# Will this change to a Trainium2 kernel pass its check?

The kernel runs 3 model parts in a row (swinl, vae, smol135) on the 8 cores of one Trainium2 chip. It is written with Tile and Bass and kept as a source tree under src/, which a build step joins into one file. The check builds it, runs it in the instruction-level simulator with the race detector on, and compares the outputs with a reference. The source before the change passes.

## The change

~~~diff
--- a/src/schedule.py
+++ b/src/schedule.py
@@ -93,22 +93,33 @@
 def finish(k):
     for _, rank in exchange.arms(k.pool):
         k.pool.wait_ge(k.sem("sent"), mixx.sent(rank) + 6 * 16 + 4 * 8)
-    out.arrived(k)
-    vout.arrived(k)
+def store(tc, *pairs):
+    tc.no_sync_barrier()
+    for arm in tc.SwitchCoreId([mybir.EngineType.SP], n=128):
+        if arm.logical % 8 == 0:
+            for out, src in pairs:
+                tc.nc.sync.dma_start(out, src)
+    tc.no_sync_barrier()
+FIRST_ONLY = {f"smol.{n}" for n in ("i2", "sign", "cosin")}
+FIRST_TOO = FIRST_ONLY | {
+    f"smol.{n}" for n in ("kc", "vc", "w_qk", "w_v", "w_o", "w_gu", "w_dn", "onesf", "maskL", "maskR", "diag", "sel", "rot", "xo", "q2")
+}
+SECOND_TOO = {"vae.y1", "vae.identf", "vae.junk", "ident", "vecs", "mhalf"}
 def run(tc, ins, outs):
     k = Ctx(tc, ins, outs)
-    nc = tc.nc
-    stage0 = nc.dram_tensor("y0_stage", [1280, 768], BF)
-    stage1 = nc.dram_tensor("y1_stage", [768, 512], BF)
-    with tc.tile_critical():
+    stage0 = tc.nc.dram_tensor("y0_stage", [1280, 768], BF)
+    stage1 = tc.nc.dram_tensor("y1_stage", [768, 512], BF)
+    first = [ap for name, ap in k.t.items() if not name.startswith("smol.") or name in FIRST_TOO] + k.bank
+    second = [ap for name, ap in k.t.items() if name.startswith("smol.") and name not in FIRST_ONLY or name in SECOND_TOO] + k.bank
+    with tc.tile_critical(done={(k.sem("vout.y1_act"), 1): first, (k.sem("vout.y1_dve"), 1): first}):
         load(k)
         swinl(k)
         vae(k, stage0, stage1)
+        out.arrived(k)
+    store(tc, (outs[0][:, :], stage0[:, :]))
+    with tc.tile_critical(done={(k.sem("y2.act"), 1): second, (k.sem("y2.dve"), 1): second}):
         smol135(k)
         finish(k)
-    for arm in tc.SwitchCoreId([mybir.EngineType.SP], n=128):
-        if arm.logical % 8 == 0:
-            nc.sync.dma_start(outs[2][:, :], k.t["smol.y2"][:16])
-            nc.sync.dma_start(outs[1][:, :], stage1[:, :])
-            nc.sync.dma_start(outs[0][:, :], stage0[:, :])
+        vout.arrived(k)
+    store(tc, (outs[1][:, :], stage1[:, :]), (outs[2][:, :], k.t["smol.y2"][:16]))
 
--- a/src/smol135/ffn.py
+++ b/src/smol135/ffn.py
@@ -91,7 +91,7 @@
         exchange.send_all(k, [exchange.transfer(arm, 0, engines, [(rows, part)], k.sem("y2.in"))], k.sem("sent"))
 def total(k):
     t = k.t
-    ident, x4T, y2 = t["vae.identf"], t["smol.x4T"], t["smol.y2"][: c.TOK]
+    ident, x4T, y2, part = t["vae.identf"], t["smol.x4T"], t["smol.y2"][: c.TOK], t["smol.part"][: c.TOK]
     for _, rank in exchange.arms(k.pe):
         if rank:
             continue
@@ -111,9 +111,11 @@
     for _, rank in exchange.arms(k.act):
         if rank == 0:
             k.act.wait_ge(k.sem("y2.pe"), 1)
-            k.act.copy(y2[:, : c.HALF], k.bank[c.B_OUT[0]][: c.TOK, : c.HALF])
+        src = k.bank[c.B_OUT[0]][: c.TOK, : c.HALF] if rank == 0 else part[:, : c.HALF]
+        k.act.copy(y2[:, : c.HALF], src).then_inc(k.sem("y2.act"), 1)
     for _, rank in exchange.arms(k.dve):
         if rank == 0:
             k.dve.wait_ge(k.sem("y2.pe"), 2)
-            k.dve.tensor_copy(y2[:, c.HALF :], k.bank[c.B_OUT[1]][: c.TOK, : c.HALF])
+        src = k.bank[c.B_OUT[1]][: c.TOK, : c.HALF] if rank == 0 else part[:, c.HALF :]
+        k.dve.tensor_copy(y2[:, c.HALF :], src).then_inc(k.sem("y2.dve"), 1)
 
--- a/src/smol135/mix.py
+++ b/src/smol135/mix.py
@@ -7,8 +7,6 @@
     p = t["smol.p"].rearrange("p (n r) -> p n r", r=c.ROWS)
     out = k.bank[c.B_MIX][: c.ROWS, : 6 * c.HD]
     k.pe.wait_ge(*landed(k, c.L_V))
-    k.pe.wait_ge(k.sem("vout.y1_act"), 1)
-    k.pe.wait_ge(k.sem("vout.y1_dve"), 1)
     for n in range(c.NT):
         k.pe.wait_ge(k.sem("scores.p"), 1 if n < 12 else 2)
         k.pe.matmul(out, p[:, n], t["smol.vc"][:, :, n], start=n == 0, stop=False)
--- a/src/smol135/plan.py
+++ b/src/smol135/plan.py
@@ -44,7 +44,6 @@
         ("smol.x4T", [5, 16], F32, "sgather", "end"),
         ("smol.xg4", [5, 16], BF, "sffn", "sffn"),
         ("smol.sq4", [5, 16], F32, "sffn", "sffn"),
-        ("smol.ss4", [16], F32, "sffn", "sffn"),
         ("smol.rs4", [16], F32, "sffn", "sffn"),
         ("smol.gate", [2, 16], F32, "sffn", "sffn"),
         ("smol.up", [2, 16], F32, "sffn", "sffn"),
--- a/src/smol135/qkv.py
+++ b/src/smol135/qkv.py
@@ -11,7 +11,6 @@
     bank = k.bank16[c.B_X][:, : 4 * c.TOK].rearrange("p (k n) -> p k n", k=4)
     k.pe.wait_ge(k.sem("vattn.out"), 1)
     for kt in range(4):
-        k.pe.wait_ge(k.sem("vout.y1_act" if kt < 2 else "vout.y1_dve"), 1)
         last = k.pe.transpose(bank[:, kt], t["vae.y1"][rows, 128 * kt : 128 * (kt + 1)], t["ident"][rows, rows])
     last.then_inc(k.sem("sqkv.x"), 1)
     k.dve.wait_ge(k.sem("sqkv.x"), 1)
~~~

## Review

The diff moves out.arrived and vout.arrived, splits one critical block into two with done lists, removes smol.ss4 from plan.py and copies smol.part on ranks other than 0 in src/smol135/ffn.py. The question is what total does around its hunk, and who writes smol.part and uses ss4 in that file.

~~~text
$ cat -n src/smol135/ffn.py | sed -n '1,80p'
1	from src.common import exchange
2	from src.common.consts import vec
3	from src.common.dt import ACT, ALU, AX
4	from src.common.stream import landed
5	from src.smol135 import config as c
6	from src.smol135.qkv import rsqrt
7	def project(k):
8	    t = k.t
9	    mixT, x4T, rows = t["smol.mixT"], t["smol.x4T"], t["smol.mixrows"][: c.TOK]
10	    bank = k.bank16[c.B_MT][:, : 5 * c.TOK].rearrange("p (k n) -> p k n", k=5)
11	    k.pe.wait_ge(k.sem("smix.in"), 16)
12	    k.pe.wait_ge(k.sem("sqkv.q2"), 2)
13	    k.pe.wait_ge(k.sem("sqkv.q2_act"), 2)
14	    at = 0
15	    for kt, n in enumerate(c.KT):
16	        last = k.pe.transpose(bank[:n, kt], rows[:, at : at + n], t["ident"][: c.TOK, : c.TOK])
17	        at += n
18	    last.then_inc(k.sem("sffn.turned"), 1)
19	    k.dve.wait_ge(k.sem("sffn.turned"), 1)
20	    k.dve.tensor_copy(mixT[:, :4], bank[:, :4]).then_inc(k.sem("sffn.mixT"), 1)
21	    k.dve.tensor_copy(mixT[:64, 4], bank[:64, 4]).then_inc(k.sem("sffn.mixT"), 1)
22	    out = k.bank[c.B_O][:, : 5 * c.TOK].rearrange("p (k n) -> p k n", k=5)
23	    k.pe.wait_ge(*landed(k, c.L_O))
24	    k.pe.wait_ge(k.sem("sffn.mixT"), 2)
25	    for m, size in enumerate(c.KT):
26	        for kt, n in enumerate(c.KT):
27	            last = k.pe.matmul(
28	                out[:size, m], t["smol.w_o"][:n, kt, 128 * m : 128 * m + size], mixT[:n, kt], start=m == kt == 0, stop=kt == 4, skip_group_check=True,
29	            )
30	    last.then_inc(k.sem("sffn.o"), 1)
31	    k.dve.wait_ge(k.sem("sffn.o"), 1)
32	    k.dve.tensor_tensor(x4T[:, :4], out[:, :4], t["smol.x3T"][:, :4], ALU.add).then_inc(k.sem("sffn.x4"), 1)
33	    k.dve.tensor_tensor(x4T[:64, 4], out[:64, 4], t["smol.x3T"][:64, 4], ALU.add).then_inc(k.sem("sffn.x4"), 1)
34	def norm(k):
35	    t, s = k.t, k.sem("sffn.dve")
36	    x4T, xg, sq = t["smol.x4T"], t["smol.xg4"], t["smol.sq4"]
37	    k.dve.wait_ge(k.sem("sffn.x4"), 2)
38	    gain = vec(k, "smol135_g_m", 0, 5).unsqueeze(2)
39	    k.dve.tensor_tensor(xg[:, :4], x4T[:, :4], gain[:, :4].to_broadcast([128, 4, c.TOK]), ALU.mult).then_inc(s, 1)
40	    k.dve.tensor_tensor(xg[:64, 4], x4T[:64, 4], gain[:64, 4].to_broadcast([64, c.TOK]), ALU.mult).then_inc(s, 1)
41	    k.dve.tensor_tensor(sq[:, :4], x4T[:, :4], x4T[:, :4], ALU.mult).then_inc(s, 1)
42	    k.dve.tensor_tensor(sq[:64, 4], x4T[:64, 4], x4T[:64, 4], ALU.mult).then_inc(s, 1)
43	    k.pe.wait_ge(s, 4)
44	    out = k.bank[c.B_MS2][:, : c.TOK]
45	    for kt, n in enumerate(c.KT):
46	        last = k.pe.matmul(out, t["smol.onesf"][:n], sq[:n, kt], start=kt == 0, stop=kt == 4)
47	    last.then_inc(k.sem("sffn.ms"), 1)
48	    rsqrt(k, t["smol.rs4"], out, "sffn.ms", "sffn.mean", "sffn.rs")
49	def hidden(k):
50	    t, s = k.t, k.sem("sffn.dve")
51	    gate, up, act, hid = (t[f"smol.{n}"][: c.HID] for n in ("gate", "up", "act", "hid"))
52	    out = k.bank[c.B_GU][: c.HID, : 4 * c.TOK].rearrange("p (m n) -> p m n", m=4)
53	    k.pe.wait_ge(*landed(k, c.L_GU))
54	    k.pe.wait_ge(s, 2)
55	    for m in range(4):
56	        for kt, n in enumerate(c.KT):
57	            last = k.pe.matmul(
58	                out[:, m], t["smol.w_gu"][:n, kt, c.HID * m : c.HID * (m + 1)], t["smol.xg4"][:n, kt], start=m == kt == 0, stop=kt == 4, skip_group_check=True,
59	            )
60	    last.then_inc(k.sem("sffn.gu"), 1)
61	    rs = t["smol.rs4"][: c.HID].unsqueeze(1).to_broadcast([c.HID, 2, c.TOK])
62	    k.dve.wait_ge(k.sem("sffn.gu"), 1)
63	    k.dve.wait_ge(k.sem("sffn.rs"), 1)
64	    k.dve.tensor_tensor(gate, out[:, 0:2], rs, ALU.mult).then_inc(s, 1)
65	    k.dve.tensor_tensor(up, out[:, 2:4], rs, ALU.mult).then_inc(s, 1)
66	    k.act.wait_ge(s, 5)
67	    k.act.activation(act, gate, ACT.Silu).then_inc(k.sem("sffn.act"), 1)
68	    k.dve.wait_ge(k.sem("sffn.act"), 1)
69	    k.dve.wait_ge(s, 6)
70	    k.dve.tensor_tensor(hid, act, up, ALU.mult).then_inc(s, 1)
71	def down(k):
72	    t = k.t
73	    part = t["smol.part"][: c.TOK]
74	    k.pe.wait_ge(*landed(k, c.L_DN))
75	    k.pe.wait_ge(k.sem("sffn.dve"), 7)
76	    k.pe.wait_ge(k.sem("scores.p"), 2)
77	    for half in (0, 1):
78	        cols = slice(c.HALF * half, c.HALF * (half + 1))
79	        for m in (0, 1):
80	            last = k.pe.matmul(k.bank[c.B_DN[half]][: c.TOK, : c.HALF], t["smol.hid"][: c.HID, m], t["smol.w_dn"][: c.HID, m, cols], start=m == 0, stop=m == 1)
~~~

Lines 73 to 80 bind smol.part to part, and the smol.ss4 name does not appear in lines 1 to 80. The writers of smol.part and the body of total were not shown, since the output ends at line 80. Which engine writes each half of part, and does anything order those writes with the new copies in total?

~~~text
$ cat -n src/smol135/ffn.py | sed -n '81,122p'
81	        last.then_inc(k.sem("sffn.down"), 1)
82	    k.act.wait_ge(k.sem("sffn.down"), 1)
83	    k.act.copy(part[:, : c.HALF], k.bank[c.B_DN[0]][: c.TOK, : c.HALF]).then_inc(k.sem("sffn.part"), 1)
84	    k.dve.wait_ge(k.sem("sffn.down"), 2)
85	    k.dve.tensor_copy(part[:, c.HALF :], k.bank[c.B_DN[1]][: c.TOK, : c.HALF]).then_inc(k.sem("sffn.part_dve"), 1)
86	    for arm, rank in exchange.arms(k.pool):
87	        engines = exchange.take(list(range(16)), rank, 0, 8)
88	        rows = t["smol.parts"][c.TOK * rank : c.TOK * (rank + 1)]
89	        k.pool.wait_ge(k.sem("sffn.part"), 1)
90	        k.pool.wait_ge(k.sem("sffn.part_dve"), 1)
91	        exchange.send_all(k, [exchange.transfer(arm, 0, engines, [(rows, part)], k.sem("y2.in"))], k.sem("sent"))
92	def total(k):
93	    t = k.t
94	    ident, x4T, y2 = t["vae.identf"], t["smol.x4T"], t["smol.y2"][: c.TOK]
95	    for _, rank in exchange.arms(k.pe):
96	        if rank:
97	            continue
98	        k.pe.wait_ge(k.sem("smix.dve"), 5)
99	        for half in (0, 1):
100	            first = True
101	            for kt, n in enumerate(c.KT):
102	                lo, hi = max(128 * kt, c.HALF * half), min(128 * kt + n, c.HALF * (half + 1))
103	                if lo < hi:
104	                    out = k.bank[c.B_OUT[half]][: c.TOK, lo - c.HALF * half : hi - c.HALF * half]
105	                    k.pe.matmul(out, x4T[:n, kt], ident[:n, lo - 128 * kt : hi - 128 * kt], start=first, stop=False, skip_group_check=True)
106	                    first = False
107	        k.pe.wait_ge(k.sem("y2.in"), 8 * 8)
108	        for half in (0, 1):
109	            cols = slice(c.HALF * half, c.HALF * (half + 1))
110	            k.pe.matmul(k.bank[c.B_OUT[half]][: c.TOK, : c.HALF], t["smol.sel"], t["smol.parts"][:, cols], start=False, stop=True, skip_group_check=True).then_inc(k.sem("y2.pe"), 1)
111	    for _, rank in exchange.arms(k.act):
112	        if rank == 0:
113	            k.act.wait_ge(k.sem("y2.pe"), 1)
114	            k.act.copy(y2[:, : c.HALF], k.bank[c.B_OUT[0]][: c.TOK, : c.HALF])
115	    for _, rank in exchange.arms(k.dve):
116	        if rank == 0:
117	            k.dve.wait_ge(k.sem("y2.pe"), 2)
118	            k.dve.tensor_copy(y2[:, c.HALF :], k.bank[c.B_OUT[1]][: c.TOK, : c.HALF])
~~~

Line 83 has ACT write the left half of part and line 85 has DVE write the right half; the new rank 1 to 7 copies of part in total carry no wait on sffn.part or sffn.part_dve. Lines 32 to 37 and 65 to 69 show DVE waiting on its own increments. What do the docs say of two accesses on one engine without a semaphore?

~~~text
$ grep -rnE 'same engine|same-engine|own engine|pipelin|race detector|in order|program order' docs
(library or docs, not printed)
~~~

The grep points to docs/trainium-docs/engines/02-vector-engine.md lines 313 to 354, where a DVE drain is said not to make an unwaited read after write on one engine safe, and held instructions are described. Does that page excuse any such pair, as the ones at src/smol135/ffn.py lines 83 and 85 with the new copies?

~~~text
$ cat -n docs/trainium-docs/engines/02-vector-engine.md | sed -n '313,356p'
(library or docs, not printed)
~~~

The page reports stale reads between two consecutive DVE operations without a semaphore, measured on trn2 under the default ordering mode, and leaves that semaphore to the author in raw Bass. It covers Vector mainly. What does src/schedule.py place between down and total on ACT and DVE, and where do out.arrived and vout.arrived stand?

~~~text
$ cat -n src/schedule.py | sed -n '40,115p'
40	    wo.run(k)
41	    ln2.statistics(k)
42	    query.turn_weights(k)
43	    ln2.turn(k)
44	    up.run(k)
45	    conv.preload(k, ACT.Silu)
46	    down.matmuls(k, 0, 0, 0, 24)
47	    down.evacuate(k, 0, 0)
48	def vae(k, stage0, stage1):
49	    down.matmuls(k, 0, 1, 0, 8)
50	    hand.transposes(k)
51	    hand.exchange_edges(k)
52	    down.matmuls(k, 0, 1, 8, 24)
53	    down.evacuate(k, 0, 1)
54	    hand.edges(k)
55	    out.send(k, stage0, 0)
56	    down.matmuls(k, 1, 0, 0, 12)
57	    conv.first_norm(k)
58	    down.matmuls(k, 1, 0, 12, 18)
59	    conv.first(k)
60	    conv.exchange_stats(k)
61	    down.matmuls(k, 1, 0, 18, 24)
62	    down.evacuate(k, 1, 0)
63	    down.matmuls(k, 1, 1, 0, 24)
64	    down.evacuate(k, 1, 1)
65	    conv.second_norm(k)
66	    out.send(k, stage0, 1)
67	    conv.second(k)
68	    conv.residual(k)
69	    prep.rotation(k)
70	    for chunk in range(9):
71	        prep.turn_keys(k, chunk, chunk % 2, (k.sem("x2.dve"), 3))
72	    query.rows_of_x2(k)
73	    query.norm(k)
74	    query.project(k)
75	    attend.run(k)
76	    vout.run(k)
77	    vout.send(k, stage1)
78	def smol135(k):
79	    smol_qkv.tokens(k)
80	    smol_qkv.norm(k)
81	    smol_qkv.project(k)
82	    smol_qkv.rotate(k)
83	    scores.matmuls(k)
84	    smol_qkv.values(k)
85	    scores.softmax(k)
86	    mix.matmuls(k)
87	    conv.preload(k, ACT.Silu)
88	    ffn.project(k)
89	    ffn.norm(k)
90	    ffn.hidden(k)
91	    ffn.down(k)
92	    ffn.total(k)
93	def finish(k):
94	    for _, rank in exchange.arms(k.pool):
95	        k.pool.wait_ge(k.sem("sent"), mixx.sent(rank) + 6 * 16 + 4 * 8)
96	    out.arrived(k)
97	    vout.arrived(k)
98	def run(tc, ins, outs):
99	    k = Ctx(tc, ins, outs)
100	    nc = tc.nc
101	    stage0 = nc.dram_tensor("y0_stage", [1280, 768], BF)
102	    stage1 = nc.dram_tensor("y1_stage", [768, 512], BF)
103	    with tc.tile_critical():
104	        load(k)
105	        swinl(k)
106	        vae(k, stage0, stage1)
107	        smol135(k)
108	        finish(k)
109	    for arm in tc.SwitchCoreId([mybir.EngineType.SP], n=128):
110	        if arm.logical % 8 == 0:
111	            nc.sync.dma_start(outs[2][:, :], k.t["smol.y2"][:16])
112	            nc.sync.dma_start(outs[1][:, :], stage1[:, :])
113	            nc.sync.dma_start(outs[0][:, :], stage0[:, :])
~~~

Lines 91 and 92 of src/schedule.py run ffn.total directly after ffn.down, so nothing on ACT or DVE there waits on sffn.part or sffn.part_dve. Lines 96 and 97 hold out.arrived and vout.arrived, which the diff moves. Does the race detector in lib/concourse treat same-engine accesses as ordered, and what does done do in tile_critical?

~~~text
$ grep -rnE 'def tile_critical|\bdone\b.*(critical|sem|tile)|same.engine|def no_sync_barrier|[Rr]ace.?[Dd]etector|relaxed_order' lib/concourse
(library or docs, not printed)
~~~

The grep points to lib/concourse/tile_rust.pyi line 849 for tile_critical and lib/concourse/race_detector.pyi line 112 for the RaceDetector class; same-engine order was not shown. What do lines 824 to 900 of the first file say of done, the counts it requires, and what no_sync_barrier orders?

~~~text
$ cat -n lib/concourse/tile_rust.pyi | sed -n '822,900p'
(library or docs, not printed)
~~~

Line 854 types done as a map from a semaphore handle and a count to a list of AP, and lines 822 to 824 show that no_sync_barrier carries no waits, but its full meaning is not shown. What do the docs say of done, and of reads after writes on one engine inside tile_critical?

~~~text
$ grep -rnE 'done=|`done`|[Ss]ame-engine (RAW|read|dep|haz)|no_sync_barrier|race detector (also|reports|flags|knows|checks|counts)' docs
(library or docs, not printed)
~~~

The grep points to docs/trainium-docs/programming-models/02-tile.md lines 118 to 179, where a critical body is raw Bass and Tile puts no waits between its instructions, even on one engine, and done has numbered rules. What do lines 116 to 180 say decides the waits on later sections?

~~~text
$ cat -n docs/trainium-docs/programming-models/02-tile.md | sed -n '116,180p'
(library or docs, not printed)
~~~

Page lines 118 and 169 leave ordering inside a body to the kernel, even within one engine; line 161 stops the build where Tile can tell that a count falls short, and line 163 where listed non-tile memory overlaps a pool or a tensor other than an alias of it. The open hazards are the copies of part, the count of each listed semaphore, a user of smol.ss4, and listed tensors that share bytes. Where does src name these semaphores and place these tiles?

~~~text
$ grep -rnE 'smol\.ss4|ss4|vout\.y1_act|vout\.y1_dve|"y2\.(act|dve)|smol\.part"|"sffn\.part|smol\.y2"|alloc_sbuf_tensor|alloc_psum|self\.bank|def arms|def arrived' src
src/swinl/out.py:10:def arrived(k):
src/vae/vout.py:49:    k.act.copy(y1[: c.Q, :256], k.bank[c.B_RES[0]][: c.Q, :256]).then_inc(k.sem("vout.y1_act"), 1)
src/vae/vout.py:51:    k.dve.tensor_copy(y1[: c.Q, 256:], k.bank[c.B_RES[1]][: c.Q, :256]).then_inc(k.sem("vout.y1_dve"), 1)
src/vae/vout.py:57:        k.pool.wait_ge(k.sem("vout.y1_act"), 1)
src/vae/vout.py:58:        k.pool.wait_ge(k.sem("vout.y1_dve"), 1)
src/vae/vout.py:60:def arrived(k):
src/schedule.py:111:            nc.sync.dma_start(outs[2][:, :], k.t["smol.y2"][:16])
src/common/ctx.py:8:        self.bank, self.bank16 = banks.place(nc)
src/common/arena.py:25:    nc.alloc_sbuf_tensor("arena", [128, SIZE // 4], list(BYTES)[1])
src/common/arena.py:28:        handle = nc.alloc_sbuf_tensor_at(name.replace(".", "_"), [128, *free], dt, offset=base + at)
src/common/banks.py:4:    wide = [nc.alloc_psum_tensor(f"bank{b}", [128, 512], F32) for b in range(BANKS)]
src/common/exchange.py:8:def arms(engine):
src/smol135/mix.py:10:    k.pe.wait_ge(k.sem("vout.y1_act"), 1)
src/smol135/mix.py:11:    k.pe.wait_ge(k.sem("vout.y1_dve"), 1)
src/smol135/plan.py:47:        ("smol.ss4", [16], F32, "sffn", "sffn"),
src/smol135/plan.py:53:        ("smol.part", [576], F32, "sffn", "end"),
src/smol135/plan.py:54:        ("smol.y2", [576], BF, "sffn", "end"),
src/smol135/ffn.py:73:    part = t["smol.part"][: c.TOK]
src/smol135/ffn.py:83:    k.act.copy(part[:, : c.HALF], k.bank[c.B_DN[0]][: c.TOK, : c.HALF]).then_inc(k.sem("sffn.part"), 1)
src/smol135/ffn.py:85:    k.dve.tensor_copy(part[:, c.HALF :], k.bank[c.B_DN[1]][: c.TOK, : c.HALF]).then_inc(k.sem("sffn.part_dve"), 1)
src/smol135/ffn.py:89:        k.pool.wait_ge(k.sem("sffn.part"), 1)
src/smol135/ffn.py:90:        k.pool.wait_ge(k.sem("sffn.part_dve"), 1)
src/smol135/ffn.py:94:    ident, x4T, y2 = t["vae.identf"], t["smol.x4T"], t["smol.y2"][: c.TOK]
src/smol135/qkv.py:14:        k.pe.wait_ge(k.sem("vout.y1_act" if kt < 2 else "vout.y1_dve"), 1)
~~~

No line in src other than src/smol135/plan.py line 47 names smol.ss4, and vout.y1_act and vout.y1_dve each have one increment, at src/vae/vout.py lines 49 and 51. src/common/arena.py lines 25 and 28 place both an arena and tensors at offsets in it. Could line 163 of the page refuse those listed tensors, as bytes shared with the arena?

~~~text
$ cat -n src/common/arena.py | sed -n '1,45p'
1	from math import prod
2	from src.common import stages
3	from src.common.dt import BYTES
4	from src.smol135 import plan as smol135
5	from src.swinl import plan as swinl
6	from src.vae import plan as vae
7	SIZE = 208_000
8	def tensors():
9	    return [*swinl.TENSORS, *vae.TENSORS, *smol135.TENSORS]
10	def check(plan):
11	    spans = []
12	    for name, at, free, dt, first, last in plan:
13	        size = prod(free) * BYTES[dt]
14	        assert at % 32 == 0 and at + size <= SIZE, (name, at, size)
15	        a, b = stages.ORDER.index(first), stages.ORDER.index(last)
16	        assert a <= b, name
17	        for other, at2, end2, a2, b2 in spans:
18	            apart = at + size <= at2 or end2 <= at or b < a2 or b2 < a
19	            assert apart, f"{name} and {other} share bytes while both are in use"
20	        spans.append((name, at, at + size, a, b))
21	def place(nc):
22	    plan = tensors()
23	    check(plan)
24	    base = (nc.sbuf_base + 31) // 32 * 32
25	    nc.alloc_sbuf_tensor("arena", [128, SIZE // 4], list(BYTES)[1])
26	    out = {}
27	    for name, at, free, dt, _, _ in plan:
28	        handle = nc.alloc_sbuf_tensor_at(name.replace(".", "_"), [128, *free], dt, offset=base + at)
29	        out[name] = handle[:]
30	    return out
~~~

Those lines place each tensor of the three plans by alloc_sbuf_tensor_at inside one arena and line 19 asserts that live spans stay apart; they do not settle whether the page's line 163 counts the arena. The copies of part weigh more. Does lib/concourse/race_detector.pyi, found earlier at line 112, say how accesses of one engine are ordered?

~~~text
$ grep -rnE 'engine|order|happens|complet|drain|retire' lib/concourse/race_detector.pyi
(library or docs, not printed)
~~~

The stub lines do not say how accesses of one engine are ordered; docs lines 325 and 118 are the basis: the first speaks of a semaphore written by hand, the second says that Tile puts no waits between the instructions of a critical body. Still open: the arena and line 163 of the page, the done lists against later users, and the arrived bodies. Does the check report a race on smol.part?

## Verdict

1. The change splits one critical section in two with done lists, drops waits on vout.y1_act and vout.y1_dve, removes smol.ss4, and makes ranks other than 0 copy smol.part into smol.y2 so that y2.act and y2.dve count there.
2. smol.ss4: the grep over src shows it only at plan.py:47, so its removal breaks no reader.
3. Counts: vout.y1_act and vout.y1_dve each have one increment (vout.py:49, 51), matching the listed 1. By the Tile page an instruction of a later body waits for the listed value of a tile on whose earlier use it depends, likely covering the dropped PE waits.
4. smol.part: ACT writes its left half at ffn.py:83, DVE its right half at ffn.py:85. Before, its user in src was the send at lines 86 to 91, behind Pool waits on sffn.part and sffn.part_dve (lines 89, 90).
5. Now, on ranks other than 0, ACT and DVE read those halves in their next copies: schedule.py:91-92 runs total directly after down, and the y2.pe waits stay under rank == 0. Those engines wait for neither semaphore. The Tile page says that Tile puts no waits between the instructions of a critical body, even on one engine, and the Vector page reports stale reads on trn2, under the default ordering mode, between consecutive DVE operations without a semaphore. This weighs most and likely fires as a data race.
6. Open: whether the arena causes a refusal, whether the done lists are complete, and the two arrived bodies. They weigh less.

Forecast: data race.

## The check

~~~text
tile_stack_swinl_vae_smol135.py: 42 modules, 1874 lines
E   concourse.bass_interp.WorkerRaceCondition: Worker process crashed during simulation: 2 (exit code 1), 3 (exit code 1), 4 (exit code 1), 5 (exit code 1), 6 (exit code 1), 7 (exit code 1), 8 (exit code 1)
E   Worker 2 raised bass_rust.RaceCondition: Single-core race (core 1)
E   READ(timed_kernel/smol_part_221) without proper synchronization with prior op WRITE(timed_kernel/smol_part_221) which is Activation instruction #143, but this READ is only synchronized with Activation instructions through #142.
E   Prior Instruction I-23707 : ACT TensorCopy wait:S[sffn_down]>=1 out=[dt.float32@timed_kernel/smol_part_221_set:[[576, 16], [1, 288]]] in=[dt.float32@bank6_set:[[512, 16], [1, 288]]]  update:S[sffn_part]++1 layer=timed_kernel
E   Current Instruction I-26927 : ACT TensorCopy out=[dt.bfloat16@timed_kernel/smol_y2_222_set:[[576, 16], [1, 288]]] in=[dt.float32@timed_kernel/smol_part_221_set:[[576, 16], [1, 288]]]  update:S[y2_act]++1 layer=timed_kernel
E   Prior WRITE AP: PhysicalAccessPattern(ap=[[576, 16], [1, 288]], offset=0, dtype=dt.float32, dynamic_ap_info=None, memref='timed_kernel/smol_part_221', memsetref='timed_kernel/smol_part_221_set', shape_register=None, bass_ap=None)
E   Current READ AP: PhysicalAccessPattern(ap=[[576, 16], [1, 288]], offset=0, dtype=dt.float32, dynamic_ap_info=None, memref='timed_kernel/smol_part_221', memsetref='timed_kernel/smol_part_221_set', shape_register=None, bass_ap=None)
E   Shadow view of prior WRITE:1971
E   Shadow view of current READ:1971
E   Prior Instruction Traceback:
E     File "test_sim_stack_swinl_vae_smol135.py", line 1161, in test_tile_stack_swinl_vae_smol135
E       _rtest()
E     File "test_sim_stack_swinl_vae_smol135.py", line 867, in test_tile_stack_swinl_vae_smol135
E       _ret = tile_stack_swinl_vae_smol135_kernel(tc, ins, outs)
E     File "src/main.py:16, in tile_stack_swinl_vae_smol135_kernel
E       schedule__run(tc, ins, outs)
E     File "src/schedule.py:121, in schedule__run
E       schedule__smol135(k)
E     File "src/schedule.py:91, in schedule__smol135
E       smol135_ffn__down(k)
E     File "src/smol135/ffn.py:83, in smol135_ffn__down
E       k.act.copy(part[:, : smol135_config__HALF], k.bank[smol135_config__B_DN[0]][: smol135_config__TOK, : smol135_config__HALF]).then_inc(k.sem("sffn.part"), 1)
E   Current Instruction Traceback:
E     File "test_sim_stack_swinl_vae_smol135.py", line 1161, in test_tile_stack_swinl_vae_smol135
E       _rtest()
E     File "test_sim_stack_swinl_vae_smol135.py", line 867, in test_tile_stack_swinl_vae_smol135
E       _ret = tile_stack_swinl_vae_smol135_kernel(tc, ins, outs)
E     File "src/main.py:16, in tile_stack_swinl_vae_smol135_kernel
E       schedule__run(tc, ins, outs)
E     File "src/schedule.py:121, in schedule__run
E       schedule__smol135(k)
E     File "src/schedule.py:92, in schedule__smol135
E       smol135_ffn__total(k)
E     File "src/smol135/ffn.py:115, in smol135_ffn__total
E       k.act.copy(y2[:, : smol135_config__HALF], src).then_inc(k.sem("y2.act"), 1)
E   caused by RuntimeError: in instruction I-26927: OpDebugInfo(OpDebugInfoData { op_name: None, tensorizer_id: None, filename: Some("tile_stack_swinl_vae_smol135.py"), lineno: Some(621), bass_funcname: Some("smol135_ffn__total"), kernel_name: Some("test_tile_stack_swinl_vae_smol135:timed_kernel"), 
E   (The other workers' errors are in this exception's `raised`, and on stderr.)
1 failed
~~~

## Finding the cause

The check did report the race: on core 1 ACT reads smol.part at src/smol135/ffn.py line 115 with only ACT instructions through 142 known finished, and the write of line 83 is 143. What do the lines of down and total now hold, and where would a wait on sffn.part and sffn.part_dve belong?

~~~text
$ cat -n src/smol135/ffn.py | sed -n '82,122p'
82	    k.act.wait_ge(k.sem("sffn.down"), 1)
83	    k.act.copy(part[:, : c.HALF], k.bank[c.B_DN[0]][: c.TOK, : c.HALF]).then_inc(k.sem("sffn.part"), 1)
84	    k.dve.wait_ge(k.sem("sffn.down"), 2)
85	    k.dve.tensor_copy(part[:, c.HALF :], k.bank[c.B_DN[1]][: c.TOK, : c.HALF]).then_inc(k.sem("sffn.part_dve"), 1)
86	    for arm, rank in exchange.arms(k.pool):
87	        engines = exchange.take(list(range(16)), rank, 0, 8)
88	        rows = t["smol.parts"][c.TOK * rank : c.TOK * (rank + 1)]
89	        k.pool.wait_ge(k.sem("sffn.part"), 1)
90	        k.pool.wait_ge(k.sem("sffn.part_dve"), 1)
91	        exchange.send_all(k, [exchange.transfer(arm, 0, engines, [(rows, part)], k.sem("y2.in"))], k.sem("sent"))
92	def total(k):
93	    t = k.t
94	    ident, x4T, y2, part = t["vae.identf"], t["smol.x4T"], t["smol.y2"][: c.TOK], t["smol.part"][: c.TOK]
95	    for _, rank in exchange.arms(k.pe):
96	        if rank:
97	            continue
98	        k.pe.wait_ge(k.sem("smix.dve"), 5)
99	        for half in (0, 1):
100	            first = True
101	            for kt, n in enumerate(c.KT):
102	                lo, hi = max(128 * kt, c.HALF * half), min(128 * kt + n, c.HALF * (half + 1))
103	                if lo < hi:
104	                    out = k.bank[c.B_OUT[half]][: c.TOK, lo - c.HALF * half : hi - c.HALF * half]
105	                    k.pe.matmul(out, x4T[:n, kt], ident[:n, lo - 128 * kt : hi - 128 * kt], start=first, stop=False, skip_group_check=True)
106	                    first = False
107	        k.pe.wait_ge(k.sem("y2.in"), 8 * 8)
108	        for half in (0, 1):
109	            cols = slice(c.HALF * half, c.HALF * (half + 1))
110	            k.pe.matmul(k.bank[c.B_OUT[half]][: c.TOK, : c.HALF], t["smol.sel"], t["smol.parts"][:, cols], start=False, stop=True, skip_group_check=True).then_inc(k.sem("y2.pe"), 1)
111	    for _, rank in exchange.arms(k.act):
112	        if rank == 0:
113	            k.act.wait_ge(k.sem("y2.pe"), 1)
114	        src = k.bank[c.B_OUT[0]][: c.TOK, : c.HALF] if rank == 0 else part[:, : c.HALF]
115	        k.act.copy(y2[:, : c.HALF], src).then_inc(k.sem("y2.act"), 1)
116	    for _, rank in exchange.arms(k.dve):
117	        if rank == 0:
118	            k.dve.wait_ge(k.sem("y2.pe"), 2)
119	        src = k.bank[c.B_OUT[1]][: c.TOK, : c.HALF] if rank == 0 else part[:, c.HALF :]
120	        k.dve.tensor_copy(y2[:, c.HALF :], src).then_inc(k.sem("y2.dve"), 1)
~~~

The message named ACT and src/smol135/ffn.py line 83 against line 115, and said that the other workers' errors are kept elsewhere. Which races, with which tiles and engines, do the lines of check.log name for the other workers, and does any of them concern the DVE half of smol.part?

~~~text
$ grep -rnE 'RaceCondition|without proper sync|[Ww]arning|Worker [0-9]+ raised' check.log
34:bass_rust.RaceCondition: Single-core race (core 1)
94:bass_rust.RaceCondition: Single-core race (core 7)
154:bass_rust.RaceCondition: Single-core race (core 2)
214:bass_rust.RaceCondition: Single-core race (core 3)
274:bass_rust.RaceCondition: Single-core race (core 5)
334:bass_rust.RaceCondition: Single-core race (core 4)
394:bass_rust.RaceCondition: Single-core race (core 6)
450:E   concourse.bass_interp.WorkerRaceCondition: Worker process crashed during simulation: 2 (exit code 1), 3 (exit code 1), 4 (exit code 1), 5 (exit code 1), 6 (exit code 1), 7 (exit code 1), 8 (exit code 1)
451:E   Worker 2 raised bass_rust.RaceCondition: Single-core race (core 1)
452:E   READ(timed_kernel/smol_part_221) without proper synchronization with prior op WRITE(timed_kernel/smol_part_221) which is Activation instruction #143, but this READ is only synchronized with Activation instructions through #142.
~~~

check.log shows a single-core race on each of cores 1 to 7, and the printed lines give the read of smol.part against Activation instruction 143 for core 1 alone; no printed line names the DVE half. Lines 116 to 120 give DVE the same form, with no wait on sffn.part_dve. Does a wait on each engine's own increment, on ranks other than 0, let the check pass?

The message names a single-core race on smol.part on core 1, and check.log lists a single-core race on each of cores 1 to 7; on core 1, ACT writes its left half at src/smol135/ffn.py line 83 and reads it at line 115. The reader knows ACT instructions finished through 142 and the write is 143. The change made the ranks other than 0 copy smol.part into smol.y2 (lines 114 and 115) so that y2.act reaches 1 there, but kept the wait under rank == 0 at line 113, for y2.pe. Tile puts no wait between two instructions of a critical body, even on one engine, and leaves their order to the kernel. The write increments sffn.part, which Pool waits for at line 89, while ACT does not. Lines 119 and 120 have the same gap on DVE, whose write at line 85 increments sffn.part_dve; no printed message names that half yet.

~~~diff
--- a/src/smol135/ffn.py
+++ b/src/smol135/ffn.py
@@ -111,11 +111,15 @@
     for _, rank in exchange.arms(k.act):
         if rank == 0:
             k.act.wait_ge(k.sem("y2.pe"), 1)
+        else:
+            k.act.wait_ge(k.sem("sffn.part"), 1)
         src = k.bank[c.B_OUT[0]][: c.TOK, : c.HALF] if rank == 0 else part[:, : c.HALF]
         k.act.copy(y2[:, : c.HALF], src).then_inc(k.sem("y2.act"), 1)
     for _, rank in exchange.arms(k.dve):
         if rank == 0:
             k.dve.wait_ge(k.sem("y2.pe"), 2)
+        else:
+            k.dve.wait_ge(k.sem("sffn.part_dve"), 1)
         src = k.bank[c.B_OUT[1]][: c.TOK, : c.HALF] if rank == 0 else part[:, c.HALF :]
         k.dve.tensor_copy(y2[:, c.HALF :], src).then_inc(k.sem("y2.dve"), 1)
 
~~~

The race on smol.part should be gone on cores 1 to 7, on ACT and on DVE, since each reader waits for the increment of its own write. The check likely passes; the remaining doubt is an error that the first race hid, in the new section boundary or the stores.

~~~text
tile_stack_swinl_vae_smol135.py: 42 modules, 1878 lines
Relative error of output 0 in the simulator: 4.070e-03
Relative error of output 1 in the simulator: 4.721e-03
Relative error of output 2 in the simulator: 5.783e-03
1 passed
~~~

The fix was run again with one part left out at a time (lines of the changed kernel):
- src/smol135/ffn.py:114: needed; without it: E   concourse.bass_interp.WorkerRaceCondition: Worker process crashed during simulation: 2 (exit code 1), 3 (exit code 1), 4 (exit code 1), 5 (exit code 1), 6 (exit code 1), 7 (exit code 1), 8 (exit c
- src/smol135/ffn.py:119: needed; without it: E   concourse.bass_interp.WorkerRaceCondition: Worker process crashed during simulation: 2 (exit code 1), 3 (exit code 1), 4 (exit code 1), 5 (exit code 1), 6 (exit code 1), 8 (exit code 1)

## Why

On ranks other than 0 the change makes ACT and DVE copy smol.part into smol.y2 in src/smol135/ffn.py, with the waits on y2.pe still under rank == 0. ACT wrote the left half at line 83 and read it at line 115 without a wait on sffn.part; the check printed a RaceCondition for that pair on core 1. DVE had the same form at lines 85 and 120, with sffn.part_dve. With both waits added for those ranks the check passed; with either one left out it ended in a WorkerRaceCondition, whose printed part names no tile.

For smol.part, the check passed where each engine that copied or sent it first waited for the increments of the writes it used, and failed where a copy on the writing engine lacked that wait.

Read before the verdict: src/smol135/ffn.py:1-80, src/smol135/ffn.py:81-122, docs/trainium-docs/engines/02-vector-engine.md:313-356, src/schedule.py:40-115, lib/concourse/tile_rust.pyi:822-900, docs/trainium-docs/programming-models/02-tile.md:116-180, src/common/arena.py:1-45.
